# Will this change to a Trainium2 kernel pass its check?

The kernel runs 3 model parts in a row (switch, bloom560, glmedge) on the 8 cores of one Trainium2 chip. It is written with Tile and Bass and kept as a source tree under src/, which a build step joins into one file. The check builds it, runs it in the instruction-level simulator with the race detector on, and compares the outputs with a reference. The source before the change passes.

## The change

~~~diff
--- a/src/bloom560/prepare.py
+++ b/src/bloom560/prepare.py
@@ -2,7 +2,6 @@
 from src.common import columns
 from src.common.arena import BF
 from src.common.kernel import ACTF, ALU
-from src.common.warm import warm
 def zero(k):
     a, g = k.a, k.nc.gpsimd
     for tile in (a.gx2, a.bx2):
@@ -10,6 +9,7 @@
     return k.pool(g.memset(a.wext2[:, :, 4:6, :], 0.0))
 def pad(k):
     a, v = k.a, k.nc.vector
+    k.act.wait(v, k.act.n)
     v.memset(a.qa2[64:128, :], 0.0)
     v.memset(a.qb2[0:64, :], 0.0)
     k.dve(v.memset(a.v2[:, :, :, 64:65], 1.0))
@@ -43,11 +43,10 @@
 def biases(k):
     nc, a, v, pe, dve = k.nc, k.a, k.nc.vector, k.pe, k.dve
     pe.wait(v, pe(columns.turn(k, a.bank(7))))
-    warm(k, 3, 4)
     cols = dve(v.tensor_copy(a.cols[:], a.bank(7).bitcast(BF)[:, 0 : columns.NT]))
     dve.wait(nc.tensor, cols)
+    pad(k)
     for m in range(3):
-        warm(k, 3, 2)
         out = a.bank(7)[:, m : m + 1]
         for t in range(KIN):
             nc.tensor.matmul(out, a.wraw2[:, m, t, :], a.ba2[:, t : t + 1], start=t == 0, stop=False)
--- a/src/bloom560/sections.py
+++ b/src/bloom560/sections.py
@@ -13,25 +13,24 @@
         k, "bloom_norm",
         pe="ps comb back_in ident z2 zeros",
         act="ps zeros y0b mv2 z2t",
-        dve="ps y0b st2 mv2 z2 qa2 qb2 v2",
+        dve="ps y0b st2 mv2 z2",
     ):
         touch(k, pe="comb", act="z2t", dve="y0b z2")
         k.act.wait(k.nc.scalar, k.act(k.nc.scalar.activation(k.a.y0b[:, 767:768], k.a.zeros[:, 0:1], ACTF.Copy)))
         front.norm(k, *combine.combine(k))
         finished(k, k.dve, "z2t")
-        prepare.pad(k)
 def attend(k):
     with section(
         k, "bloom_attention",
         pe="ps ident vrows wraw2 ba2 wext2 bx2 wqkv2 zall2_0 zall2_1 vt2 qa2 qb2 k2 p2 pt2 v2 nat2 zeros",
         act="ps zeros bias2 qa2 vt2 v2 s2 negm2 p2 pt2 mix2",
-        dve="ps cols bias2 qb2 k2 alibi2 negm2 s2 pt2 rec2 nat2 mix2",
+        dve="ps cols bias2 qa2 qb2 k2 v2 alibi2 negm2 s2 pt2 rec2 nat2 mix2",
         pool="strip3",
     ):
         glm_front.constants(k)
         touch(k, pe="wqkv2", act="qa2 vt2 v2 p2", dve="k2 qb2 s2 mix2")
         biases = prepare.biases(k)
-        warm(k, 3, 9)
+        warm(k, 3, 10)
         rest(k, "z2t")
         load.load_up(k, (6,))
         k.dve.wait(k.nc.sync, biases)
@@ -52,7 +51,7 @@
         rest(k, "mix2")
         late = load.load_down(k, range(4, 8))
         outproj.begin(k)
-        warm(k, 2, 7)
+        warm(k, 2, 4)
         ticks = outproj.project(k)
         k.pe.wait(nc.sync, ticks[-1])
         loaded = glm_load.load_gate_up(k) | {"g": gain}
--- a/src/common/softmax.py
+++ b/src/common/softmax.py
@@ -1,5 +1,6 @@
 from src.common.arena import BF
 from src.common.kernel import ACTF, ALU
+from src.common.warm import warm
 COLUMNS = (slice(0, 65), slice(65, 130))
 def spread(half, i, n, turned):
     if n == 4:
@@ -128,11 +129,14 @@
         self.mix(n - 3)
         self.turn(n - 1, slice(1, 2))
         self.copy(n - 1)
+        warm(self.k, 1, 1)
         self.send(n - 8, 4)
         self.mix(n - 2)
         self.normalize(n - 4, 3)
         self.mix(n - 1)
+        warm(self.k, 1, 2)
         self.send(n - 4, 3, on_act=True)
         self.normalize(n - 1, 1)
         self.send(n - 1, 1)
+        warm(self.k, 1, 5)
 
--- a/src/glmedge/sections.py
+++ b/src/glmedge/sections.py
@@ -1,5 +1,4 @@
 from src.common.order import finished, section
-from src.common.stream import rest
 from src.common.warm import touch, warm
 from src.glmedge import mlp
 def feed(k):
@@ -12,7 +11,7 @@
         k.nc.scalar.preload_act_table_set("silu_and_others")
         touched = touch(k, pe="w3g own3 y1b", act="x4 gate3 part3_0", spare=4)
         mlp.residual(k)
-        warm(k, 3, 11)
+        warm(k, 3, 5)
         turned = mlp.turn(k)
         k.pe.wait(k.nc.sync, k.pe.n)
         warm(k, 3, 3)
@@ -24,6 +23,5 @@
         mlp.add_up(k, 0)
         finished(k, k.act, "y2_0")
         finished(k, k.dve, "y2_0")
-        mlp.add_up(k, 1)
-        rest(k, "part3_1")
+        k.pe.wait(k.nc.sync, mlp.add_up(k, 1))
 
--- a/src/schedule.py
+++ b/src/schedule.py
@@ -27,9 +27,9 @@
         exchange(k, [(a.x4n[:], a.z4[1:32:2, :])], repeat="R j f -> S (R j) f")
         y1.send()
         glm.feed(k)
-        on_rank0(k, lambda: y0.store(range(4)))
+        on_rank0(k, lambda: (y0.store(range(4)), y1.own(), y1.store(range(2))))
         exchange(k, [(a.parts3_0[:], a.part3_0[:]), (a.parts3_1[:], a.part3_1[:])], rearrange="R (S j) f -> S (R j) f", sizes=dict(j=16))
         glm.finish(k)
-        on_rank0(k, lambda: (y1.own(), y1.store(range(4))))
+        on_rank0(k, lambda: y1.store(range(2, 4)))
         blocks_to_rank0(k, [(a.y2_0, a.y2all_0, slice(0, 1024)), (a.y2_1, a.y2all_1, slice(1024, 2048))], k.outs[2])
 
--- a/src/switch/sections.py
+++ b/src/switch/sections.py
@@ -89,7 +89,6 @@
         k.pool.wait(nc.scalar, zeros)
         k.pool.wait(nc.tensor, late)
         attention.Attention(k, x, ones, {0: [*keys, (k.dve, own)], 1: [(k.act, first_v)]}).run()
-        warm(k, 0, 4)
 def dispatch(k):
     a = k.a
     with section(
~~~

## Review

The diff moves pad(k) from the bloom_norm section into biases in bloom_attention, with a new wait k.act.wait(v, k.act.n), and drops the warm calls there. The question is which memory pad and zero write, what biases waits for, and in which order the bias matrix products read and write bank 7.

~~~text
$ cat -n src/bloom560/prepare.py | sed -n '1,75p'
1	from src.bloom560.config import BIG, KIN
2	from src.common import columns
3	from src.common.arena import BF
4	from src.common.kernel import ACTF, ALU
5	from src.common.warm import warm
6	def zero(k):
7	    a, g = k.a, k.nc.gpsimd
8	    for tile in (a.gx2, a.bx2):
9	        g.memset(tile[:], 0.0)
10	    return k.pool(g.memset(a.wext2[:, :, 4:6, :], 0.0))
11	def pad(k):
12	    a, v = k.a, k.nc.vector
13	    v.memset(a.qa2[64:128, :], 0.0)
14	    v.memset(a.qb2[0:64, :], 0.0)
15	    k.dve(v.memset(a.v2[:, :, :, 64:65], 1.0))
16	def alongside(k):
17	    a, g, v, s, pool, dve, act = k.a, k.nc.gpsimd, k.nc.vector, k.nc.scalar, k.pool, k.dve, k.act
18	    ints = a.alibi2[:, 1, :].bitcast(a.counti.dtype)
19	    pool.wait(v, pool(g.iota(ints, pattern=[[1, 1024]], base=-896, channel_multiplier=-1)))
20	    dve.wait(v, dve(v.tensor_scalar_mul(a.alibi2[:, 0, :], ints, a.slope2[:, 0:1])))
21	    yield
22	    scaled = dve(v.tensor_scalar_mul(a.alibi2[:, 1, :], ints, a.slope2[:, 1:2]))
23	    yield
24	    dve.wait(g, scaled)
25	    for h in range(2):
26	        out = a.alibi2[:, h, :]
27	        last = g.affine_select(out=out, in_=out, pattern=[[-1, 1024]], compare_op=ALU.is_ge, fill=-BIG, base=896, channel_multiplier=1)
28	    pool(last)
29	    for f, b in ((a.ga2f, a.ga2), (a.gx2f, a.gx2), (a.gm2f, a.gm2)):
30	        v.tensor_copy(f[:], b[:])
31	    cast = dve(v.tensor_copy(a.bm2f[:], a.bm2[:]))
32	    dve.wait(s, cast)
33	    dve.wait(v, cast)
34	    scaled = None
35	    for t in range(KIN + 1):
36	        if scaled is not None:
37	            act.wait(v, scaled)
38	            out = a.wqkv2[0:43, t - 1, :, :]
39	            dve(v.scalar_tensor_tensor(out, a.wext2[0:43, :, t - 1, :], a.gx2f[0:43, t - 1 : t], out, op0=ALU.mult, op1=ALU.add))
40	        if t < KIN:
41	            scaled = act(s.activation(a.wqkv2[:, t, :, :], a.wraw2[:, :, t, :], ACTF.Copy, scale=a.ga2f[:, t : t + 1]))
42	        yield
43	def biases(k):
44	    nc, a, v, pe, dve = k.nc, k.a, k.nc.vector, k.pe, k.dve
45	    pe.wait(v, pe(columns.turn(k, a.bank(7))))
46	    warm(k, 3, 4)
47	    cols = dve(v.tensor_copy(a.cols[:], a.bank(7).bitcast(BF)[:, 0 : columns.NT]))
48	    dve.wait(nc.tensor, cols)
49	    for m in range(3):
50	        warm(k, 3, 2)
51	        out = a.bank(7)[:, m : m + 1]
52	        for t in range(KIN):
53	            nc.tensor.matmul(out, a.wraw2[:, m, t, :], a.ba2[:, t : t + 1], start=t == 0, stop=False)
54	        for t in range(KIN):
55	            last = nc.tensor.matmul(out, a.wext2[0:43, m, t, :], a.bx2[0:43, t : t + 1], start=False, stop=t == KIN - 1)
56	    pe.wait(v, pe(last))
57	    dve.wait(v, cols)
58	    at = columns.AT["bloom560_b_q"]
59	    dve.wait(v, dve(v.tensor_tensor(a.bias2[:, 0:3], a.bank(7)[:, 0:3], a.cols[:, at : at + 3], op=ALU.add)))
60	    return dve(v.tensor_scalar(a.bias2[:, 3:4], a.bias2[:, 0:1], 0.125, None, op0=ALU.mult))
~~~

pad (lines 11-15) writes qa2[64:128], qb2[0:64] and v2[..., 64:65] on the vector engine; biases waits for the turn and for cols. From the diff of bloom560/sections.py: which waits in attend and in the norm section stand around biases, and where does attention begin?

~~~text
$ cat -n src/bloom560/sections.py | sed -n '1,80p'
1	from src.bloom560 import attention, front, load, mlp, outproj, prepare
2	from src.common.kernel import ACTF
3	from src.common.norm import LN_EXP
4	from src.common.order import finished, section
5	from src.common.stream import rest
6	from src.common.warm import touch, warm
7	from src.glmedge import front as glm_front
8	from src.glmedge import load as glm_load
9	from src.glmedge import mlp as glm_mlp
10	from src.switch import combine
11	def begin(k):
12	    with section(
13	        k, "bloom_norm",
14	        pe="ps comb back_in ident z2 zeros",
15	        act="ps zeros y0b mv2 z2t",
16	        dve="ps y0b st2 mv2 z2 qa2 qb2 v2",
17	    ):
18	        touch(k, pe="comb", act="z2t", dve="y0b z2")
19	        k.act.wait(k.nc.scalar, k.act(k.nc.scalar.activation(k.a.y0b[:, 767:768], k.a.zeros[:, 0:1], ACTF.Copy)))
20	        front.norm(k, *combine.combine(k))
21	        finished(k, k.dve, "z2t")
22	        prepare.pad(k)
23	def attend(k):
24	    with section(
25	        k, "bloom_attention",
26	        pe="ps ident vrows wraw2 ba2 wext2 bx2 wqkv2 zall2_0 zall2_1 vt2 qa2 qb2 k2 p2 pt2 v2 nat2 zeros",
27	        act="ps zeros bias2 qa2 vt2 v2 s2 negm2 p2 pt2 mix2",
28	        dve="ps cols bias2 qb2 k2 alibi2 negm2 s2 pt2 rec2 nat2 mix2",
29	        pool="strip3",
30	    ):
31	        glm_front.constants(k)
32	        touch(k, pe="wqkv2", act="qa2 vt2 v2 p2", dve="k2 qb2 s2 mix2")
33	        biases = prepare.biases(k)
34	        warm(k, 3, 9)
35	        rest(k, "z2t")
36	        load.load_up(k, (6,))
37	        k.dve.wait(k.nc.sync, biases)
38	        load.load_up(k, (2, 7))
39	        load.load_row_biases(k)
40	        load.load_down(k, range(4))
41	        attention.attention(k, biases)
42	def feed(k):
43	    nc = k.nc
44	    with section(
45	        k, "bloom_mlp",
46	        pe="ps zeros ones brow2 ident y0b got2 wo2 z3 h3t hid2 y1b " + " ".join(f"wd2_{i}" for i in range(8)),
47	        act="ps zeros mv2 shift2 z3 h3t gm2f bm2f hid2 cols r3 gate3",
48	        dve="g3 g3f w3u",
49	    ):
50	        gain = glm_load.load_gain(k)
51	        touch(k, pe="wo2 wu2_0 wu2_3 wu2_6 wu2_2 wu2_7 wd2_0 wd2_1", act="hid2", dve="z3 h3t")
52	        rest(k, "mix2")
53	        late = load.load_down(k, range(4, 8))
54	        outproj.begin(k)
55	        warm(k, 2, 7)
56	        ticks = outproj.project(k)
57	        k.pe.wait(nc.sync, ticks[-1])
58	        loaded = glm_load.load_gate_up(k) | {"g": gain}
59	        ready = outproj.norm(k, ticks)
60	        glm_front.own_rows(k)
61	        finished(k, k.dve, "own3")
62	        gelu = mlp.up(k, ready)
63	        finished(k, k.pe, *(f"wu2_{i}" for i in range(8)))
64	        k.pe.wait(nc.sync, k.pe.n)
65	        glm_load.load_down(k)
66	        nc.scalar.preload_act_table_set(LN_EXP)
67	        glm_mlp.fold(k, loaded, "gate", range(8))
68	        done = mlp.down(k, gelu, late)
69	        warm(k, 3, 10)
70	        glm_front.scale(k, glm_front.round_rows(k, done))
71	        finished(k, k.dve, *"ps st2 mv2 shift2 z3 h3t gm2f bm2f junk3 r3 strip3 w3g z4".split())
72	        glm_mlp.fold(k, loaded, "up", range(8))
~~~

attend calls touch with act="qa2 vt2 v2 p2" and dve="k2 qb2 s2 mix2" before biases. The question, from the touch and warm names in the diff: what touch writes and where, and which bank and columns a warm call writes.

~~~text
$ cat -n src/common/warm.py | sed -n '1,60p'
1	from src.common.kernel import ACTF
2	def warm(k, bank, n):
3	    out = k.a.bank(bank) if isinstance(bank, int) else bank
4	    for _ in range(n):
5	        k.nc.tensor.matmul(out, k.a.zeros[:, 0:128], k.a.zeros[:], start=True, stop=True)
6	def touch(k, pe="", act="", dve="", bank=7, spare=6):
7	    nc, column = k.nc, k.a.first_column
8	    for name in pe.split():
9	        nc.tensor.matmul(k.a.bank(bank)[0:1, 0:1], column(name), k.a.zeros[:, 0:1], start=True, stop=True)
10	    for names, eng, c, row in ((act, nc.scalar, k.act, 0), (dve, nc.vector, k.dve, 32)):
11	        cells = [column(name) for name in names.split()] + [k.a.bank(spare)[row : row + 1, 0:1]]
12	        for cell in cells:
13	            rows = slice(0, 128) if cell.shape[0] == 128 else slice(row, row + 1)
14	            last = eng.activation(cell, k.a.zeros[rows, 0:1], ACTF.Copy) if eng is nc.scalar else eng.memset(cell, 0.0)
15	        c.wait(eng, c(last))
16	    return k.dve.n
~~~

The first look showed pad and biases; sections.py opens each phase with section(...) and calls rest and finished inside some of them. From those names, the question is what section does with its per-engine tile lists and what finished signals.

~~~text
$ cat -n src/common/order.py | sed -n '1,70p'
1	from contextlib import contextmanager
2	class Counter:
3	    def __init__(self, tc, name, engine):
4	        self.sem, self.engine, self.n = tc.alloc_semaphore(name), engine, 0
5	        self.seen = {}
6	    def __call__(self, ins, by=1):
7	        ins.then_inc(self.sem, by)
8	        self.n += by
9	        return self.n
10	    def wait(self, engine, tick):
11	        if tick > self.seen.get(engine, 0):
12	            engine.wait_ge(self.sem, tick)
13	            self.seen[engine] = tick
14	    def reset(self):
15	        self.n, self.seen = 0, {}
16	def finished(k, counter, *names):
17	    k.early.setdefault((counter.sem, counter.n), []).extend(getattr(k.a, x)[:] for x in names)
18	@contextmanager
19	def section(k, name, **uses):
20	    counters = dict(pe=k.pe, act=k.act, dve=k.dve, pool=k.pool)
21	    for c in counters.values():
22	        c.reset()
23	    k.stream.reset()
24	    k.early, done = {}, {}
25	    with k.tc.tile_critical(name=name, done=done):
26	        yield
27	        for which, names in uses.items():
28	            c = counters[which]
29	            assert c.n, (name, which)
30	            done.setdefault((c.sem, c.n), []).extend(getattr(k.a, x)[:] for x in names.split())
31	        for key, tensors in (*k.early.items(), *k.stream.done.items()):
32	            done.setdefault(key, []).extend(tensors)
~~~

touch writes first columns on scalar and vector, besides single cells of PSUM banks, and makes scalar and vector each wait for its own last tick; a Counter wait is skipped once seen covers the tick; done maps pairs of semaphore and count to lists of tiles. From attention.attention(k, biases) at sections.py line 41: does the tensor engine wait for a vector tick after pad before it reads qa2, qb2 or v2?

~~~text
$ cat -n src/bloom560/attention.py | sed -n '1,80p'
1	from src.bloom560.qkv import K, Q, TURNED, V, Projection
2	from src.common.softmax import Units, spread
3	class Attention(Units):
4	    order = [(0, range(0, 4)), (1, range(0, 4)), (0, range(4, 8)), (1, range(7, 3, -1))]
5	    units = [(h, i, 128 * i + 128) for h, tiles in order for i in tiles]
6	    on_dve = (1, 3, 5, 7, 9, 11, 13)
7	    def __init__(self, k, projections):
8	        super().__init__(k)
9	        a, self.projections = k.a, projections
10	        self.key, self.v = a.k2, a.v2
11	        self.s, self.p, self.pt, self.nat, self.negm, self.rec, self.back = a.s2, a.p2, a.pt2, a.nat2, a.negm2, a.rec2, a.ident
12	    def wait_for(self, c, *what):
13	        for m in what:
14	            for counter, tick in self.projections[c].ticks[m]:
15	                counter.wait(self.k.nc.tensor, tick)
16	    def score(self, u):
17	        if u % 8 == 0:
18	            self.wait_for(u // 8, Q, K)
19	        if u == 8:
20	            self.wait_for(1, TURNED)
21	        super().score(u)
22	    def turn(self, u, *only):
23	        if u == 1:
24	            self.wait_for(0, V)
25	        super().turn(u, *only)
26	    def mix(self, u):
27	        if u % 8 == 0:
28	            self.wait_for(u // 8, TURNED)
29	        super().mix(u)
30	    def q(self, head, tile):
31	        return (self.k.a.qb2 if head else self.k.a.qa2)[:, 128 * tile : 128 * tile + 128]
32	    def bias(self, head, tile, n):
33	        return self.k.a.alibi2[:, head, 1024 - n : 1024]
34	    def weights(self, p, j):
35	        return p[:, 128 * j : 128 * j + 128]
36	    def sent(self, g, i, n, turned, on_act):
37	        return spread(self.k.a.mix2[64 * (g % 2) : 64 * (g % 2) + 64, :, 64 * (g // 2) : 64 * (g // 2) + 64], i, n, turned)
38	def attention(k, biases):
39	    k.dve.wait(k.nc.scalar, biases)
40	    k.dve.wait(k.nc.vector, biases)
41	    one, two = Projection(k, 0, (1, 0, 5, 7)), Projection(k, 1, (1, 3, 3, 1))
42	    first, second = range(3), range(3, 6)
43	    one.project(K)
44	    one.project(Q)
45	    one.project(V, first)
46	    Attention(k, (one, two)).run({
47	        (1, "score"): lambda: one.project(V, second), (2, "score"): lambda: two.project(K, first),
48	        (2, "turn"): one.turn, (2, "mix"): lambda: two.project(K, second),
49	        (3, "mix"): lambda: two.project(Q, first, one.ticks[Q]), (4, "turn"): lambda: two.project(Q, second),
50	        (5, "turn"): lambda: two.project(V, first, two.ticks[K]), (6, "turn"): lambda: two.project(V, second),
51	        (7, "turn"): two.turn,
52	    })
~~~

order.py showed that done maps a pair of semaphore and count to the tiles listed for it at the section end, and that reset clears counts. From the diff of softmax.py, which adds warm(self.k, 1, ...) to the tail: which banks do the score, turn and mix steps use, and who reads bank 1 there?

~~~text
$ cat -n src/common/softmax.py | sed -n '1,80p'
1	from src.common.arena import BF
2	from src.common.kernel import ACTF, ALU
3	COLUMNS = (slice(0, 65), slice(65, 130))
4	def spread(half, i, n, turned):
5	    if n == 4:
6	        return [(half.rearrange("p s (b j) -> p b s j", b=2), turned.rearrange("p (b s j) -> p b s j", b=2, s=8))]
7	    pairs, at = [], 0
8	    while n:
9	        m, b, s = 2 - i % 2 if n > 1 else 1, i // 2, 4 * (i % 2)
10	        pairs.append((half[:, s : s + 4 * m, 32 * b : 32 * b + 32], turned[:, at : at + 128 * m].rearrange("p (s j) -> p s j", j=32)))
11	        i, n, at = i + m, n - m, at + 128 * m
12	    return pairs
13	class Units:
14	    key = v = s = p = pt = nat = negm = rec = back = None
15	    units = on_dve = ()
16	    def __init__(self, k):
17	        self.k, self.t, self.last = k, {}, len(self.units) - 1
18	    def wait(self, engine, *key):
19	        counter, tick = self.t[key]
20	        counter.wait(engine, tick)
21	    def mixed(self, u):
22	        return (6 + u // 4 % 2 if u < self.last else 7 - u // 4 % 2), self.units[u][1] % 4
23	    def halves(self, u):
24	        n = self.units[u][2] // 128
25	        mid = (n + 1) // 2 if u == self.last else n
26	        return [(i, lo, hi, bank) for i, lo, hi, bank in ((0, 0, mid, 4 + u % 2), (1, mid, n, 0)) if lo < hi]
27	    def score(self, u):
28	        k, nc, (head, tile, n) = self.k, self.k.nc, self.units[u]
29	        if u >= 2:
30	            self.wait(nc.tensor, "max", u - 2)
31	        out = k.a.bank(2 * (u % 2), 2)
32	        for x in range(0, n, 512):
33	            last = nc.tensor.matmul(out[:, x : min(n, x + 512)], self.q(head, tile), self.key[:, x : min(n, x + 512)], start=True, stop=True)
34	        self.t["score", u] = k.pe, k.pe(last)
35	    def maximum(self, u):
36	        k, v, (head, tile, n) = self.k, self.k.nc.vector, self.units[u]
37	        self.wait(v, "score", u)
38	        if u >= 2:
39	            self.wait(v, "exp", u - 2, 0)
40	        self.t["max", u] = k.dve, k.dve(v.tensor_tensor_reduce(
41	            out=self.s[:, u % 2, 0:n], in0=k.a.bank(2 * (u % 2), 2)[:, 0:n], in1=self.bias(head, tile, n), scale=-1.0, scalar=3.0e38,
42	            op0=ALU.add, op1=ALU.min, accum_out=self.negm[:, u : u + 1],
43	        ))
44	    def exp(self, u):
45	        k, s = self.k, self.k.nc.scalar
46	        self.wait(s, "max", u)
47	        if u >= 2:
48	            self.wait(s, "turn", u - 2, 0)
49	        for i, lo, hi, _ in self.halves(u):
50	            x = slice(128 * lo, 128 * hi)
51	            self.t["exp", u, i] = k.act, k.act(s.activation(self.p[:, u % 2, x], self.s[:, u % 2, x], ACTF.Exp, bias=self.negm[:, u : u + 1], scale=-1.0))
52	    def turn(self, u, only=slice(None)):
53	        k, nc = self.k, self.k.nc
54	        for i, lo, hi, bank in self.halves(u)[only]:
55	            self.wait(nc.tensor, "exp", u, i)
56	            if u >= 2:
57	                self.wait(nc.tensor, *(("max", u - 1) if i else ("copy", u - 2, 0)))
58	            for j in range(lo, hi):
59	                last = nc.tensor.transpose(k.a.bank(bank, dtype=BF)[:, 128 * (j - lo) : 128 * (j - lo) + 128], self.weights(self.p[:, u % 2, :], j), k.a.ident[:])
60	            self.t["turn", u, i] = k.pe, k.pe(last)
61	    def copy(self, u):
62	        k, nc = self.k, self.k.nc
63	        on_dve = u in self.on_dve or u == self.last
64	        eng, c, copy = (nc.vector, k.dve, nc.vector.tensor_copy) if on_dve else (nc.scalar, k.act, nc.scalar.copy)
65	        for i, lo, hi, bank in self.halves(u):
66	            self.wait(eng, "turn", u, i)
67	            if u >= 2 and not i:
68	                self.wait(eng, "mix", u - 2)
69	            self.t["copy", u, i] = c, c(copy(self.pt[:, u % 2, 128 * lo : 128 * hi], k.a.bank(bank, dtype=BF)[:, 0 : 128 * (hi - lo)]))
70	    def mix(self, u):
71	        k, nc, (bank, place), taken = self.k, self.k.nc, self.mixed(u), COLUMNS[self.units[u][0]]
72	        if u % 4 == 0 and u >= 8:
73	            self.wait(nc.tensor, "sent", u - 8)
74	        if u == self.last:
75	            self.wait(nc.tensor, "sent", u - 7)
76	        out, v, n = k.a.bank(bank)[:, 128 * place : 128 * place + 65], self.v[:].rearrange("p j h e -> p j (h e)"), self.units[u][2] // 128
77	        for i, lo, hi, _ in self.halves(u):
78	            self.wait(nc.tensor, "copy", u, i)
79	            for j in range(lo, hi):
80	                last = nc.tensor.matmul(out, self.pt[:, u % 2, 128 * j : 128 * j + 128], v[:, j, taken], start=j == 0, stop=j == n - 1)
~~~

The lines of softmax.py from 80 on hold the tail into which the diff inserts its warm calls. The question is where in the tail the three new warm calls stand against the normalize, send and mix steps, and which waits the tensor engine meets before each.

~~~text
$ cat -n src/common/softmax.py | sed -n '80,140p'
80	                last = nc.tensor.matmul(out, self.pt[:, u % 2, 128 * j : 128 * j + 128], v[:, j, taken], start=j == 0, stop=j == n - 1)
81	        self.t["mix", u] = k.pe, k.pe(last)
82	    def places(self, first, n):
83	        lo = min(self.mixed(u)[1] for u in range(first, first + n))
84	        return slice(lo, lo + n)
85	    def normalize(self, first, n):
86	        k, v, at = self.k, self.k.nc.vector, self.places(first, n)
87	        out = k.a.bank(self.mixed(first)[0]).rearrange("p (u e) -> p u e", u=4)[:, at, :]
88	        self.wait(v, "mix", first + n - 1)
89	        k.dve.wait(v, k.dve(v.reciprocal(self.rec[:, at], out[:, :, 64])))
90	        self.t["nat", first] = k.dve, k.dve(v.tensor_tensor(self.nat[:, at, :], out[:, :, 0:64], self.rec[:, at].unsqueeze(2).broadcast_to([128, n, 64]), op=ALU.mult))
91	    def send(self, first, n, on_act=False):
92	        k, nc, at, head = self.k, self.k.nc, self.places(first, n), self.units[first][0]
93	        self.wait(nc.tensor, "nat", first)
94	        turned = k.a.bank(self.mixed(first)[0], dtype=BF)[0:64, 0:512]
95	        for u in range(at.start, at.stop):
96	            last = nc.tensor.transpose(turned[:, 128 * u : 128 * u + 128], self.nat[:, u, :], self.back[:])
97	        eng, c = (nc.scalar, k.act) if on_act else (nc.vector, k.dve)
98	        k.pe.wait(eng, k.pe(last))
99	        for out, in_ in self.sent(first // 4, at.start, n, turned[:, 128 * at.start : 128 * at.stop], on_act):
100	            last = self.deliver(eng, head, out, in_, on_act)
101	        self.t["sent", first] = c, c(last)
102	    def deliver(self, eng, head, out, in_, on_act):
103	        return eng.copy(out, in_) if on_act else eng.tensor_copy(out, in_)
104	    def run(self, beside):
105	        n = self.last + 1
106	        for step in range(n):
107	            at = lambda place: beside[step, place]() if (step, place) in beside else None
108	            self.score(step)
109	            self.maximum(step)
110	            if step >= 1:
111	                self.exp(step - 1)
112	            at("score")
113	            if step >= 2:
114	                self.turn(step - 2)
115	                self.copy(step - 2)
116	            at("turn")
117	            if step >= 3:
118	                self.mix(step - 3)
119	            at("mix")
120	            if step % 4 == 3 and step >= 7:
121	                self.normalize(step - 7, 4)
122	            if step % 4 == 0 and step >= 8:
123	                self.send(step - 8, 4)
124	        self.exp(n - 1)
125	        self.turn(n - 2)
126	        self.copy(n - 2)
127	        self.turn(n - 1, slice(0, 1))
128	        self.mix(n - 3)
129	        self.turn(n - 1, slice(1, 2))
130	        self.copy(n - 1)
131	        self.send(n - 8, 4)
132	        self.mix(n - 2)
133	        self.normalize(n - 4, 3)
134	        self.mix(n - 1)
135	        self.send(n - 4, 3, on_act=True)
136	        self.normalize(n - 1, 1)
137	        self.send(n - 1, 1)
~~~

The waits hold in bloom: dve.wait(scalar, biases), attention.py 39, puts pad before the scalar work, and turn (57) waits for max of the previous unit before the second half. From the diff of glmedge/sections.py, k.pe.wait(k.nc.sync, mlp.add_up(k, 1)): what does add_up return, and on which counter is that tick?

~~~text
$ cat -n src/glmedge/mlp.py | sed -n '1,80p'
1	from src.common.arena import BF
2	from src.common.kernel import ACTF, ALU
3	from src.common.order import finished
4	from src.glmedge.config import FT, KT
5	BANKS = (0, 1, 2, 7)
6	def fold(k, loaded, name, tiles):
7	    a, v, dve = k.a, k.nc.vector, k.dve
8	    if "g" in loaded:
9	        for ticket in loaded.pop("g"):
10	            v.wait_ge(*ticket)
11	        dve.wait(v, dve(v.tensor_copy(a.g3f[:], a.g3[:])))
12	    for ticket in loaded.pop(name, ()):
13	        v.wait_ge(*ticket)
14	    w = a.w3g if name == "gate" else a.w3u
15	    for t in tiles:
16	        last = v.tensor_scalar_mul(w[:, 0, t, :], w[:, 0, t, :], a.g3f[:, 0, t : t + 1])
17	    dve.wait(v, dve(last))
18	    for t in tiles:
19	        last = v.scalar_tensor_tensor(w[:, 0, t, :], w[:, 1, t, :], a.g3f[:, 1, t : t + 1], w[:, 0, t, :], op0=ALU.mult, op1=ALU.add)
20	    dve(last)
21	def turn(k):
22	    nc, a, act = k.nc, k.a, k.act
23	    ticks = []
24	    for half, bank in enumerate((5, 6)):
25	        out = a.bank(bank, dtype=BF)[:, 0:512]
26	        for t in range(4):
27	            last = nc.tensor.transpose(out[:, 128 * t : 128 * t + 128], a.x4n[:, 4 * half + t :: KT], a.ident[:])
28	        k.pe.wait(nc.scalar, k.pe(last))
29	        ticks.append(act(nc.scalar.copy(a.x4[:, 4 * half : 4 * half + 4, :], out.rearrange("p (k r) -> p k r", k=4))))
30	    return ticks
31	def gate_up(k, turned, touched):
32	    nc, a, pe, v, s, dve, act = k.nc, k.a, k.pe, k.nc.vector, k.nc.scalar, k.dve, k.act
33	    hid = a.hid3[:].rearrange("p m t -> p (m t)")
34	    ticks = []
35	    for i, w in enumerate((a.w3g, a.w3u)):
36	        for first, n in ((0, 4), (4, 2)):
37	            if first:
38	                k.dve.wait(nc.tensor, touched)
39	            for m in range(first, first + n):
40	                out = a.bank(3 + 2 * i + first // 4)[:, 128 * (m % 4) : 128 * (m % 4) + 128]
41	                for t in range(KT):
42	                    act.wait(nc.tensor, turned[i or t // 4])
43	                    last = nc.tensor.matmul(out, w[:, 0, t, 128 * m : 128 * m + 128], a.x4[:, t, :], start=t == 0, stop=t == KT - 1)
44	            tick = pe(last)
45	            pe.wait(v if i else s, tick)
46	            lo, hi = 128 * first, 128 * (first + n)
47	            if i == 0:
48	                gate = act(s.activation(a.gate3[:, lo:hi], a.bank(3 + first // 4)[:, 0 : hi - lo], ACTF.Silu))
49	            else:
50	                act.wait(v, gate)
51	                ticks.append(dve(v.tensor_tensor(hid[:, lo:hi], a.gate3[:, lo:hi], a.bank(5 + first // 4)[:, 0 : hi - lo], op=ALU.mult)))
52	    return ticks
53	def residual(k):
54	    a = k.a
55	    for n in range(4):
56	        k.nc.tensor.matmul(a.bank(BANKS[n]), a.own3[0:32, :], a.y1b[0:32, 512 * (n % 2) : 512 * (n % 2) + 512], start=True, stop=False)
57	def down(k, hid):
58	    nc, a, pe = k.nc, k.a, k.pe
59	    for n in range(4):
60	        for m in range(FT):
61	            k.dve.wait(nc.tensor, hid[m // 4])
62	            last = nc.tensor.matmul(a.bank(BANKS[n]), a.hid3[:, m, :], a.wd3[:, m, 512 * n : 512 * n + 512], start=False, stop=m == FT - 1)
63	        eng, c, copy = (nc.vector, k.dve, nc.vector.tensor_copy) if n % 2 else (nc.scalar, k.act, nc.scalar.copy)
64	        pe.wait(eng, pe(last))
65	        c(copy((a.part3_1 if n // 2 else a.part3_0)[:, 512 * (n % 2) : 512 * (n % 2) + 512], a.bank(BANKS[n])))
66	        if n == 1:
67	            finished(k, k.act, "part3_0")
68	            finished(k, k.dve, "part3_0")
69	def add_up(k, half):
70	    nc, a, pe = k.nc, k.a, k.pe
71	    parts, y2 = ((a.parts3_0, a.y2_0), (a.parts3_1, a.y2_1))[half]
72	    for n in range(2):
73	        cols, out = slice(512 * n, 512 * n + 512), a.bank(BANKS[2 * half + n])[0:16, :]
74	        tick = pe(nc.tensor.matmul(out, a.same16[:], parts[:, cols], start=True, stop=True))
75	        eng, c, copy = (nc.vector, k.dve, nc.vector.tensor_copy) if n % 2 else (nc.scalar, k.act, nc.scalar.copy)
76	        pe.wait(eng, tick)
77	        c(copy(y2[0:16, cols], out))
78	    return tick
~~~

Two questions follow from the diff. Where do on_rank0, y1, own, store, rest and the row stores stand, and how does rest, removed from the glmedge finish, act? This grep over src lists definitions and a part of the sites where they are used.

~~~text
$ grep -rnE 'def (on_rank0|own|store|rest|send|exchange|blocks_to_rank0|reset)\b|\brest\(|\.own\(|\.store\(|y1 =|y0 =|stream\.|\.send\(\)' src
src/bloom560/sections.py:35:        rest(k, "z2t")
src/bloom560/sections.py:52:        rest(k, "mix2")
src/bloom560/load.py:24:        k.stream.load(k.a.wo2, k.a.wo2[:, i : i + 4, :], w[:, i : i + 4, :])
src/bloom560/load.py:29:        k.stream.load(tile, tile[:], w[:, c, :])
src/bloom560/load.py:33:    return {c: k.stream.load(tile, tile[:], w[c, :, :, :]) for c, tile in tiles.items()}
src/bloom560/load.py:36:        k.stream.load(k.a.brow2, k.a.brow2[0:1, i, :], k.ins[f"bloom560_{name}"][:].unsqueeze(0))
src/switch/sections.py:83:        own = qkv.own(k, 0, queries)
src/switch/sections.py:107:        rest(k, "mix1")
src/switch/sections.py:127:        rest(k, "sent")
src/switch/front.py:9:        ticket = k.stream.load(k.a.x1all, k.a.x1all[:, 4 * half + i : 4 * half + i + 2, :], x[:, i : i + 2, :])
src/switch/attention.py:20:        self.ready[4] = [(k.dve, qkv.own(k, 1, tick))]
src/switch/load.py:14:            k.stream.load(wo1, wo1[rows, h::2, :], w[head, :, :, :])
src/switch/load.py:16:    k.stream.load(k.a.xo, k.a.xo[:], src(k.ins["switch_x"], k.pid_sp * (32 * D), (256 * D, 4), (D, 32), (1, D)))
src/switch/load.py:22:    return [k.stream.load(tile, tile[:, n * i : n * i + n, :], w[:, n * i : n * i + n, :]) for i in range(3)]
src/switch/qkv.py:12:    return {m: k.stream.load(a.w_raw, a.w_raw[:, m, :, :], ins[f"switch_w_{'qkv'[m]}"][:, :].rearrange("(p k) c -> p k c", p=128)) for m in names}
src/switch/qkv.py:31:def own(k, n, ready):
src/schedule.py:9:    y0, y1 = Rows(k, a.y0b, None, k.outs[0]), Rows(k, a.y1b, a.y1all, k.outs[1])
src/schedule.py:23:        y0.own()
src/schedule.py:25:        y0.send()
src/schedule.py:28:        y1.send()
src/schedule.py:30:        on_rank0(k, lambda: y0.store(range(4)))
src/schedule.py:33:        on_rank0(k, lambda: (y1.own(), y1.store(range(4))))
src/common/stream.py:7:    def reset(self):
src/common/stream.py:22:def rest(k, name):
src/common/stream.py:23:    k.stream.load(getattr(k.a, name), k.a.first_column(name)[0:1, :], k.ins["bloom560_b_o"][0:1].unsqueeze(0))
src/common/order.py:14:    def reset(self):
src/common/order.py:23:    k.stream.reset()
src/common/order.py:31:        for key, tensors in (*k.early.items(), *k.stream.done.items()):
src/common/columns.py:9:    return k.stream.load(tile, tile[0:rows, 0:n], vec[first : first + rows * n].rearrange("(p c) -> p c", c=n))
src/common/columns.py:12:    return [k.stream.load(rows, rows[AT[name] : AT[name] + n, :], k.ins[name][:].rearrange("(c p) -> c p", p=128)) for name, n in TURNED]
src/common/exchange.py:5:def exchange(k, parts, **pattern):
src/common/exchange.py:12:def on_rank0(k, work):
src/common/exchange.py:36:    def own(self):
src/common/exchange.py:38:    def send(self):
src/common/exchange.py:41:    def store(self, blocks):
src/common/exchange.py:46:def blocks_to_rank0(k, tiles, out):
src/common/softmax.py:91:    def send(self, first, n, on_act=False):
src/glmedge/sections.py:28:        rest(k, "part3_1")
src/glmedge/load.py:13:        k.stream.load(k.a.wd3, k.a.wd3[:, i : i + 2, :], w[:, i : i + 2, :])
~~~

add_up (mlp.py 69-78) returns a pe tick from line 74 and the wait goes on the sync engine, so the counter fits; rest is stream.py 22-23, a load into row 0 of a first column. From on_rank0, own and store in the schedule hunk: which engine queues and which tiles do they use, and does an early y1.own collide with y1.send or the blocks?

~~~text
$ cat -n src/common/exchange.py | sed -n '1,70p'
1	from concourse import mybir
2	from concourse.replica_groups import get_cc_xor_peer_info
3	from src.common.arena import BF
4	from src.common.kernel import CORES
5	def exchange(k, parts, **pattern):
6	    sent = k.nc.gpsimd.remote_dma_broadcast_local_sem_inc * len(parts)
7	    with k.tc.collective(replica_groups=CORES, shared_outs=[out for out, _ in parts], sems=len(parts) + 1) as cc:
8	        for (out, in_), sem in zip(parts, cc.sems):
9	            inc = cc.remote_dma_broadcast_einops(out, in_, remote_sem=sem, local_sem=cc.sems[-1], **pattern)
10	            cc.wait_inc(sem, inc, acquire=[out])
11	        cc.wait_inc(cc.sems[-1], sent, acquire_for_writing=[in_ for _, in_ in parts], block_collective=True)
12	def on_rank0(k, work):
13	    for arm in k.tc.SwitchCoreId([mybir.EngineType.SP], n=128):
14	        if arm.logical % 8 == 0:
15	            work()
16	def to_rank0(k, moves):
17	    tc = k.tc
18	    with tc.collective(replica_groups=CORES, shared_outs=[every for _, every, _ in moves], sems=len(moves), stream=moves[0][0].tensor.name) as cc:
19	        for arm in tc.SwitchCoreId([mybir.EngineType.Pool], n=128):
20	            rank = arm.logical % 8
21	            if rank:
22	                peer = get_cc_xor_peer_info(arm.logical, rank, node_id_4=arm.node_id_4)
23	                route = dict(pid=peer.peer_pid, routing_id=peer.peer_routing_id, dma_engine_mask=peer.peer_dma_mask)
24	                for (part, _, place), sem in zip(moves, cc.sems):
25	                    cc.remote_dma(place(rank), part, remote_sem=sem, **route)
26	                continue
27	            cc.wait_entry_barrier(synchronizes=[])
28	            masks = [get_cc_xor_peer_info(arm.logical ^ r, r, node_id_4=arm.node_id_4).peer_dma_mask for r in range(1, 8)]
29	            for (_, every, _), sem in zip(moves, cc.sems):
30	                cc.wait_inc(sem, sum(mask.bit_count() for mask in masks), acquire=[every])
31	class Rows:
32	    def __init__(self, k, tile, every, out):
33	        self.k, self.tile, self.through_hbm = k, tile, every is None
34	        self.every = k.nc.dram_tensor(f"{tile.name}_all", [8, 128, tile.shape[1]], BF) if self.through_hbm else every
35	        self.rows = out[:, :].rearrange("(b r j) f -> b j r f", b=4, r=8)
36	    def own(self):
37	        self.k.nc.sync.dma_start(out=self.rows[:, :, 0, :], in_=self.tile[:])
38	    def send(self):
39	        every, hbm = self.every, self.through_hbm
40	        to_rank0(self.k, [(self.tile[:], every[:, :, :], (lambda rank: every[rank, :, :]) if hbm else (lambda rank: every[:, rank, :]))])
41	    def store(self, blocks):
42	        for b in blocks:
43	            rows = slice(32 * b, 32 * b + 32)
44	            part = self.every[1:, rows, :].rearrange("r j f -> j r f") if self.through_hbm else self.every[rows, 1:, :]
45	            self.k.nc.sync.dma_start(out=self.rows[b, :, 1:, :], in_=part)
46	def blocks_to_rank0(k, tiles, out):
47	    sync = k.nc.sync
48	    place = lambda every: lambda rank: every[16 * rank : 16 * rank + 16, :]
49	    for tile, _, cols in tiles:
50	        k.nc.scalar.dma_start(out=out[0:16, cols], in_=tile[0:16, :])
51	    to_rank0(k, [(tile[0:16, :], every[:, :], place(every)) for tile, every, _ in tiles])
52	    on_rank0(k, lambda: [sync.dma_start(out=out[16:, cols], in_=every[16:, :]) for _, every, cols in tiles])
~~~

exchange.py is opened for the y1 stores. From the diff of glmedge/sections.py, which removes rest and makes sync wait for the tick of add_up(k, 1): which tiles does the finish section list, on which counters, and in what order do finished and add_up stand?

~~~text
$ cat -n src/glmedge/sections.py | sed -n '1,30p'
1	from src.common.order import finished, section
2	from src.common.stream import rest
3	from src.common.warm import touch, warm
4	from src.glmedge import mlp
5	def feed(k):
6	    with section(
7	        k, "glm_mlp",
8	        pe="ps w3g w3u x4n x4 own3 y1b hid3 wd3 zeros ident",
9	        act="ps zeros gate3 part3_1 x4",
10	        dve="ps gate3 hid3 part3_1",
11	    ):
12	        k.nc.scalar.preload_act_table_set("silu_and_others")
13	        touched = touch(k, pe="w3g own3 y1b", act="x4 gate3 part3_0", spare=4)
14	        mlp.residual(k)
15	        warm(k, 3, 11)
16	        turned = mlp.turn(k)
17	        k.pe.wait(k.nc.sync, k.pe.n)
18	        warm(k, 3, 3)
19	        mlp.down(k, mlp.gate_up(k, turned, touched))
20	def finish(k):
21	    with section(k, "glm_sum", pe="ps same16 parts3_0 parts3_1 zeros", act="ps zeros y2_1", dve="ps y2_1"):
22	        touch(k, pe="same16", act="y2_0", spare=4)
23	        warm(k, 3, 4)
24	        mlp.add_up(k, 0)
25	        finished(k, k.act, "y2_0")
26	        finished(k, k.dve, "y2_0")
27	        mlp.add_up(k, 1)
28	        rest(k, "part3_1")
~~~

The switch hunk deletes warm(k, 0, 4) after Attention(...).run(), and run now ends with warm on bank 1. From that: how does the switch Attention define its units, halves and the last unit, and does a reader of bank 1 stay without a wait before the new warm calls?

~~~text
$ cat -n src/switch/attention.py | sed -n '1,70p'
1	import concourse.bass as bass
2	from src.common.softmax import Units, spread
3	from src.switch import qkv
4	class Attention(Units):
5	    units = [(0, i, 1024) for i in range(8)] + [(1, i, 1024) for i in range(4)]
6	    on_dve = (1, 3, 5, 7, 9)
7	    def __init__(self, k, tokens, ones, ready):
8	        super().__init__(k)
9	        a = k.a
10	        self.key, self.v = a.k1, a.v1
11	        self.s, self.p, self.pt, self.nat, self.negm, self.rec, self.back = a.s1, a.p1, a.pt1, a.nat1, a.negm1, a.rec1, a.flip
12	        self.tokens, self.ones, self.ready = tokens, ones, ready
13	    def first_v(self):
14	        qkv.project_v(self.k, 1, self.tokens, range(2))
15	    def second_v(self):
16	        self.v1 = qkv.values(self.k, 1, qkv.project_v(self.k, 1, self.tokens, range(2, 4)), self.ones)
17	    def second_q(self):
18	        k = self.k
19	        tick = qkv.queries(k, 1, qkv.project(k, qkv.Q, 1, self.tokens), on_act=False)
20	        self.ready[4] = [(k.dve, qkv.own(k, 1, tick))]
21	    def shared_q(self):
22	        self.ready[8] = [(self.k.dve, qkv.shared(self.k))]
23	    def score(self, u):
24	        for counter, tick in self.ready.get(u, ()):
25	            counter.wait(self.k.nc.tensor, tick)
26	        super().score(u)
27	    def turn(self, u, *only):
28	        if u == 1:
29	            self.k.act.wait(self.k.nc.tensor, self.v1)
30	        super().turn(u, *only)
31	    def mix(self, u):
32	        if u == 0:
33	            self.k.act.wait(self.k.nc.tensor, self.v1)
34	        super().mix(u)
35	    def q(self, head, tile):
36	        return (self.k.a.qb1 if head else self.k.a.qa1)[:, 128 * tile : 128 * tile + 128]
37	    def bias(self, head, tile, n):
38	        table, at = (self.k.a.bias_b, 128 * (3 - tile)) if head else (self.k.a.bias_a, 128 * (7 - tile))
39	        return table[:, at : at + n]
40	    def weights(self, p, j):
41	        return p[:, 512 * (j // 4) + j % 4 : 512 * (j // 4) + 512 : 4]
42	    def sent(self, g, i, n, turned, on_act):
43	        k = self.k
44	        if g < 2:
45	            return spread(k.a.mix1[0:64, :, 64 * g : 64 * g + 64], i, n, turned)
46	        half = k.half_s if on_act else k.half
47	        return spread(Shifted(k.a.mix1[64:128, :, :], half * 64), i, n, turned)
48	    def run(self):
49	        super().run({
50	            (1, "score"): self.first_v, (2, "score"): self.second_v, (3, "score"): self.second_q, (6, "mix"): self.shared_q,
51	        })
52	class Shifted:
53	    def __init__(self, tile, at):
54	        self.tile, self.at = tile, at
55	    def __getitem__(self, key):
56	        rows, receivers, columns = key
57	        return self.tile[rows, receivers, bass.ds(self.at + columns.start, columns.stop - columns.start)]
58	    def rearrange(self, pattern, **sizes):
59	        return self.tile[:, :, bass.ds(self.at, 64)].rearrange(pattern, **sizes)
~~~

The switch units end at u = 11, so the second half of the last turn exists and waits for max of unit 10, the reader of banks 0 and 1; the new warm calls follow it. y1.own and y1.store read y1b and y1all, write rows of the output and go on sync. finish lists neither part3_1 nor a stream tile apart from the removed rest. The question for the check is whether anything left open, such as arena placement or section ends, fires.

## Verdict

1. The change moves pad into biases, puts warm calls on bank 1 into Units.run, brings y1.own and y1.store(range(2)) forward and swaps rest for a pe wait on sync.
2. pad: the norm section formerly ordered it. Now touch (warm.py 10-15) writes the first columns of qa2 and v2 on scalar, and k.act.wait orders pad behind it. biases returns a later vector tick; attention.py 39-40 makes scalar and vector wait for it. score waits for Q and K ticks (attention.py 18); mix waits for copy, which follows exp and max. These lie likely behind pad; qkv.py of bloom560 was not read.
3. Bank 1: units 14 and 10 (bloom, switch) are the last even ones, their scores lie in banks 0-1. softmax.py 57 makes the second half of the last turn wait for max of u-1, before all three warm calls. The last mix uses bank 6 or 7, the last half bank 0. Closed there.
4. finish: add_up returns the pe tick of line 74, already waited for by vector, and sync now waits for it too; feed line 17 waits alike. No deadlock seen.
5. y1.own and y1.store (exchange.py 36-45) read y1b and y1all and write separate rows of the output; every later block keeps its source.
6. Open: arena placement of qa2, qb2, v2 and part3_1, and trailing uncounted warm calls before the section after. Tile likely handles the placement. This risk weighs most, and likely comes out well.

Forecast: passes.

## The check

~~~text
tile_stack_switch_bloom560_glmedge.py: 40 modules, 1708 lines
Relative error of output 0 in the simulator: 4.140e-03
Relative error of output 1 in the simulator: 6.874e-03
Relative error of output 2 in the simulator: 7.981e-03
1 passed
~~~

## What the pass rests on

The check passed, so the placement left open did not fire. The likely decisive line is k.act.wait(v, k.act.n) in pad: touch writes the first column of qa2 on scalar, pad its rows 64-127 on vector. biases waits first for columns.turn; does columns.turn make any engine wait for a scalar tick?

~~~text
$ cat -n src/common/columns.py | sed -n '1,30p'
1	from src.common.arena import BF
2	TURNED = (("bloom560_b_up", 32), ("bloom560_b_q", 1), ("bloom560_b_k", 1), ("bloom560_b_v", 1))
3	AT, NT = {}, 0
4	for _name, _n in TURNED:
5	    AT[_name] = NT
6	    NT += _n
7	def direct(k, tile, name, n, first=0, rows=128):
8	    vec = k.ins[name][:]
9	    return k.stream.load(tile, tile[0:rows, 0:n], vec[first : first + rows * n].rearrange("(p c) -> p c", c=n))
10	def load_turned(k):
11	    rows = k.a.vrows
12	    return [k.stream.load(rows, rows[AT[name] : AT[name] + n, :], k.ins[name][:].rearrange("(c p) -> c p", p=128)) for name, n in TURNED]
13	def turn(k, out):
14	    return k.nc.tensor.transpose(out.bitcast(BF)[:, 0:NT], k.a.vrows[0:NT, :], k.a.ident[0:NT, 0:NT])
15	def turned(a, name, i=0):
16	    return a.cols[:, AT[name] + i : AT[name] + i + 1]
~~~

The same question for the calls before pad in attend, glm_front.constants, and for the shape of the first column of qa2, qb2 and v2: which lines in src define constants and first_column and allocate qa2 and v2?

~~~text
$ grep -rnE 'def constants|def first_column|qa2|\bv2\b|act\.wait\(' src
src/bloom560/sections.py:19:        k.act.wait(k.nc.scalar, k.act(k.nc.scalar.activation(k.a.y0b[:, 767:768], k.a.zeros[:, 0:1], ACTF.Copy)))
src/bloom560/sections.py:25:        pe="ps ident vrows wraw2 ba2 wext2 bx2 wqkv2 zall2_0 zall2_1 vt2 qa2 qb2 k2 p2 pt2 v2 nat2 zeros",
src/bloom560/sections.py:26:        act="ps zeros bias2 qa2 vt2 v2 s2 negm2 p2 pt2 mix2",
src/bloom560/sections.py:27:        dve="ps cols bias2 qa2 qb2 k2 v2 alibi2 negm2 s2 pt2 rec2 nat2 mix2",
src/bloom560/sections.py:31:        touch(k, pe="wqkv2", act="qa2 vt2 v2 p2", dve="k2 qb2 s2 mix2")
src/bloom560/mlp.py:11:            act.wait(nc.tensor, ticks[g - 4])
src/bloom560/mlp.py:29:            k.act.wait(nc.tensor, ticks[m // 4])
src/bloom560/front.py:17:    act.wait(v, three)
src/bloom560/front.py:20:    act.wait(s, act(s.activation(a.mv2[:, 1:2], a.mv2[:, 1:2], ACTF.Ln, bias=EPS)))
src/bloom560/front.py:21:    act.wait(v, act(s.activation(a.mv2[:, 1:2], a.mv2[:, 1:2], ACTF.Exp, scale=-0.5)))
src/bloom560/front.py:22:    act.wait(v, rounded)
src/bloom560/plan.py:12:        ("y0b", [768], BF), ("z2", [768], BF), ("z2t", [2, 6, 64], BF), ("qa2", [1024], BF), ("qb2", [1024], BF), ("k2", [1024], BF),
src/bloom560/plan.py:13:        ("vt2", [1024], BF), ("v2", [8, 2, 65], BF), ("nat2", [4, 64], BF), end=A0 + 22_016,
src/bloom560/outproj.py:30:    act.wait(s, act(s.activation(a.mv2[:, 1:2], a.mv2[:, 1:2], ACTF.Ln, bias=EPS)))
src/bloom560/outproj.py:32:    act.wait(v, rstd)
src/bloom560/outproj.py:38:    act.wait(nc.tensor, second)
src/bloom560/attention.py:10:        self.key, self.v = a.k2, a.v2
src/bloom560/attention.py:31:        return (self.k.a.qb2 if head else self.k.a.qa2)[:, 128 * tile : 128 * tile + 128]
src/bloom560/prepare.py:12:    k.act.wait(v, k.act.n)
src/bloom560/prepare.py:13:    v.memset(a.qa2[64:128, :], 0.0)
src/bloom560/prepare.py:15:    k.dve(v.memset(a.v2[:, :, :, 64:65], 1.0))
src/bloom560/prepare.py:37:            act.wait(v, scaled)
src/bloom560/qkv.py:29:        one = k.act(s.activation(a.qa2[head_a, cols], bank[head_a, :], ACTF.Identity, bias=a.bias2[head_a, 3:4], scale=0.125))
src/bloom560/qkv.py:40:        out = a.v2[:, 4 * c : 4 * c + 4, :, 0:64]
src/switch/experts.py:33:        k.act.wait(v, k.act(s.activation(a.relu1[:, m % 2, :], out[:, 0:SLOTS], ACTF.Relu)))
src/switch/front.py:30:        act.wait(s, act(s.activation(r, r, ACTF.Ln, bias=EPS)))
src/switch/outproj.py:24:    act.wait(v, squared)
src/switch/outproj.py:26:    act.wait(s, act(s.activation(a.rr[:, 0:1], a.rr[:, 0:1], ACTF.Ln)))
src/switch/outproj.py:29:    act.wait(v, rstd)
src/switch/outproj.py:30:    act.wait(s, rstd)
src/switch/outproj.py:32:    act.wait(nc.tensor, act(s.activation(a.h1[:, 512:D], a.ps[:, 512:D], ACTF.Copy, scale=a.rr[:, 0:1])))
src/switch/attention.py:29:            self.k.act.wait(self.k.nc.tensor, self.v1)
src/switch/attention.py:33:            self.k.act.wait(self.k.nc.tensor, self.v1)
src/common/arena.py:26:    def first_column(self, name):
src/glmedge/mlp.py:42:                    act.wait(nc.tensor, turned[i or t // 4])
src/glmedge/mlp.py:50:                act.wait(v, gate)
src/glmedge/front.py:7:def constants(k):
src/glmedge/front.py:22:    act.wait(v, act(mean_square(nc, s, a.gate3[:, 0:512], a.ps[:, mid:hi], R, a.r3[:, 1:2])))
src/glmedge/front.py:27:    act.wait(s, act(s.activation(a.r3[:, 0:1], a.r3[:, 0:1], ACTF.Ln)))
src/glmedge/front.py:32:    k.act.wait(k.nc.vector, rstd)
~~~

columns.turn (line 14) is a transpose on tensor and waits for no scalar tick; the grep shows prepare.py 12 as the one scalar wait on vector before pad in biases. The question for the run: without line 12, is the touch of qa2 on scalar (warm.py 14) still ordered before the memset of qa2[64:128] at line 13?

prepare.py 12 makes vector wait for the last scalar tick of touch. touch in attend writes the first column of qa2 on scalar, likely over 128 partitions, and pad line 13 clears qa2[64:128] on vector. The waits of biases before pad, pe.wait and dve.wait, join vector and tensor and carry no scalar tick, and columns.turn adds none. Without line 12 both engines write column 0 of partitions 64-127 with no order between them, so the race detector should report a data race.

~~~diff
--- a/src/bloom560/prepare.py
+++ b/src/bloom560/prepare.py
@@ -9,7 +9,6 @@
     return k.pool(g.memset(a.wext2[:, :, 4:6, :], 0.0))
 def pad(k):
     a, v = k.a, k.nc.vector
-    k.act.wait(v, k.act.n)
     v.memset(a.qa2[64:128, :], 0.0)
     v.memset(a.qb2[0:64, :], 0.0)
     k.dve(v.memset(a.v2[:, :, :, 64:65], 1.0))
~~~

Data race: the race detector reports a RaceCondition on qa2 between the scalar activation in touch (warm.py 14) and the vector memset of qa2[64:128] at prepare.py line 12 after the edit.

~~~text
tile_stack_switch_bloom560_glmedge.py: 40 modules, 1707 lines
E   concourse.bass_interp.WorkerRaceCondition: Worker process crashed during simulation: 1 (exit code 1), 2 (exit code 1), 3 (exit code 1), 4 (exit code 1), 5 (exit code 1), 6 (exit code 1), 7 (exit code 1), 8 (exit code 1)
E   Worker 1 raised bass_rust.RaceCondition: Single-core race (core 0)
E   WRITE(timed_kernel/qa2_203) without proper synchronization with prior op WRITE(timed_kernel/qa2_203) which is Activation instruction #89, but this WRITE is only synchronized with Activation instructions through #88.
E   Prior Instruction I-1999 : ACT Activation out=[dt.bfloat16@timed_kernel/qa2_203_set:[[1024, 128], [1, 1]]] in=[dt.bfloat16@timed_kernel/zeros_105_set:[[512, 128], [1, 1]], 0, 1, 0] func=ActivationFunctionType.Copy  layer=timed_kernel
E   Current Instruction I-2015 : DVE Memset out=[dt.uint32@timed_kernel/qa2_203_set+32768:[[512, 64], [1, 512]]] mode=Const constant=0  layer=timed_kernel
E   Prior WRITE AP: PhysicalAccessPattern(ap=[[1024, 128], [1, 1]], offset=0, dtype=dt.bfloat16, dynamic_ap_info=None, memref='timed_kernel/qa2_203', memsetref='timed_kernel/qa2_203_set', shape_register=None, bass_ap=None)
E   Current WRITE AP: PhysicalAccessPattern(ap=[[512, 64], [1, 512]], offset=32768, dtype=dt.uint32, dynamic_ap_info=None, memref='timed_kernel/qa2_203', memsetref='timed_kernel/qa2_203_set', shape_register=None, bass_ap=None)
E   Shadow view of prior WRITE:542
E   Shadow view of current WRITE:1010
E   Prior Instruction Traceback:
E     File "test_sim_stack_switch_bloom560_glmedge.py", line 1161, in test_tile_stack_switch_bloom560_glmedge
E       _rtest()
E     File "test_sim_stack_switch_bloom560_glmedge.py", line 867, in test_tile_stack_switch_bloom560_glmedge
E       _ret = tile_stack_switch_bloom560_glmedge_kernel(tc, ins, outs)
E     File "src/main.py:29, in tile_stack_switch_bloom560_glmedge_kernel
E       schedule__run(k)
E     File "src/schedule.py:22, in schedule__run
E       bloom560_sections__attend(k)
E     File "src/bloom560/sections.py:31, in bloom560_sections__attend
E       common_warm__touch(k, pe="wqkv2", act="qa2 vt2 v2 p2", dve="k2 qb2 s2 mix2")
E     File "src/common/warm.py:14, in common_warm__touch
E       last = eng.activation(cell, k.a.zeros[rows, 0:1], common_kernel__ACTF.Copy) if eng is nc.scalar else eng.memset(cell, 0.0)
E   Current Instruction Traceback:
E     File "test_sim_stack_switch_bloom560_glmedge.py", line 1161, in test_tile_stack_switch_bloom560_glmedge
E       _rtest()
E     File "test_sim_stack_switch_bloom560_glmedge.py", line 867, in test_tile_stack_switch_bloom560_glmedge
E       _ret = tile_stack_switch_bloom560_glmedge_kernel(tc, ins, outs)
E     File "src/main.py:29, in tile_stack_switch_bloom560_glmedge_kernel
E       schedule__run(k)
E     File "src/schedule.py:22, in schedule__run
E       bloom560_sections__attend(k)
E     File "src/bloom560/sections.py:32, in bloom560_sections__attend
E       biases = bloom560_prepare__biases(k)
E     File "src/bloom560/prepare.py:47, in bloom560_prepare__biases
E       bloom560_prepare__pad(k)
E     File "src/bloom560/prepare.py:12, in bloom560_prepare__pad
E       v.memset(a.qa2[64:128, :], 0.0)
E   caused by RuntimeError: in instruction I-2015: OpDebugInfo(OpDebugInfoData { op_name: None, tensorizer_id: None, filename: Some("tile_stack_switch_bloom560_glmedge.py"), lineno: Some(740), bass_funcname: Some("bloom560_prepare__pad"), kernel_name: Some("test_tile_stack_switch_bloom560_glmedge:timed_kernel"), 
E   (The other workers' errors are in this exception's `raised`, and on stderr.)
1 failed
~~~

## Why

In the changed kernel, touch in attend (warm.py 14) writes the first column of qa2 over 128 partitions on the scalar engine, and pad then clears qa2[64:128] on the vector engine. The wait k.act.wait(v, k.act.n) at prepare.py 12 orders the second write behind the first. With that line removed, worker 1 raised RaceCondition for these two writes, activation I-1999 and memset I-2015. This isolates the wait for qa2; the runs do not isolate v2, the bank 1 warm calls, the y1 stores or the wait on sync in finish. With both qa2 writes in bloom_attention, touch before pad, the version with the scalar-tick wait passed and the one without it raced; the source before the change, with pad in the earlier bloom_norm section, passed.

Read before the verdict: src/bloom560/prepare.py:1-75, src/bloom560/sections.py:1-80, src/common/warm.py:1-60, src/common/order.py:1-70, src/bloom560/attention.py:1-80, src/common/softmax.py:1-80, src/common/softmax.py:80-140, src/glmedge/mlp.py:1-80, src/common/exchange.py:1-70, src/glmedge/sections.py:1-30, src/switch/attention.py:1-70.
